# Will this change to a Trainium2 kernel pass its check?

The kernel runs 3 model parts in a row (bitnet, griffin, tinyllama) on the 8 cores of one Trainium2 chip. It is written with Tile and Bass and kept as a source tree under src/, which a build step joins into one file. The check builds it, runs it in the instruction-level simulator with the race detector on, and compares the outputs with a reference. The source before the change passes.

## The change

~~~diff
--- a/src/common/consts.py
+++ b/src/common/consts.py
@@ -12,6 +12,7 @@
     "eps": ("fix", 2304, [128, 1], F32),
     "one": ("fix", 2336, [128, 1], F32),
     "lnhalf": ("fix", 2368, [128, 1], F32),
+    "zero": ("fix", 6080, [128, 16]),
 }
 EPS = 1e-6
 def make(f):
@@ -30,9 +31,10 @@
             for k in (3, 5, 7):
                 nc.gpsimd.wait_ge(f.pool.sem, n)
                 n = f.pool.up(nc.gpsimd.affine_select(out=c.parity[:, odd, :], in_=c.parity[:, odd, :], pattern=[[0, 128]], compare_op=OP.not_equal, fill=0.0, base=-(k - odd), channel_multiplier=1))
+        f.dve.up(nc.vector.memset(c.zero[:], 0.0))
         f.dve.up(nc.vector.memset(c.eps[:], EPS))
         f.dve.up(nc.vector.memset(c.one[:], 1.0))
         n = f.dve.up(nc.vector.memset(c.lnhalf[:], -0.6931471805599453))
-        s.finish(f.dve, n, c.eps, c.one, c.lnhalf)
+        s.finish(f.dve, n, c.eps, c.one, c.lnhalf, c.zero)
         s.finish(f.pool, f.pool.at, c.ident, c.ones, c.causal, c.ones32, c.parity)
 
--- a/src/common/frame.py
+++ b/src/common/frame.py
@@ -15,5 +15,5 @@
         self.gathers = 0
     def place(self, prefix, table):
         return self.arena.place_all(prefix, table)
-ORDERED = {mybir.EngineType.PE, mybir.EngineType.Activation, mybir.EngineType.DVE, mybir.EngineType.SP}
+ORDERED = {mybir.EngineType.PE, mybir.EngineType.Activation, mybir.EngineType.DVE, mybir.EngineType.Pool}
 
--- /dev/null
+++ b/src/common/warm.py
@@ -0,0 +1,10 @@
+from src.common.lines import section
+def spin(f, s, count, bank):
+    zero, out = f.consts.zero, f.banks[bank]
+    for _ in range(count):
+        inst = f.nc.tensor.matmul(out[:], lhsT=f.consts.ident[:], rhs=zero[:, :1].broadcast_to([128, 512]), start=True, stop=True)
+    s.finish(f.pe, f.pe.up(inst), zero, f.consts.ident, out)
+def wait(f, name, count, bank=7):
+    with section(f, f"warm_{name}") as s:
+        spin(f, s, count, bank)
+
--- a/src/schedule.py
+++ b/src/schedule.py
@@ -2,7 +2,7 @@
 from src.bitnet import loads as bitnet_loads
 from src.bitnet.config import SPEC as BITNET_SPEC
 from src.bitnet.plan import BACK, FRONT, WEIGHTS
-from src.common import consts, vectors
+from src.common import consts, vectors, warm
 from src.common.exchange import gather
 from src.common.frame import ORDERED
 from src.griffin import branches, gates, prepare
@@ -42,6 +42,7 @@
     f.stream.load("bitnet_heads", bitnet_loads.heads(f, w))
     consts.make(f)
     f.ids.read_all()
+    warm.wait(f, "start", 16)
     vectors.turn(f, True)
     lift.run(f, m, w)
     mixed = [t[:] for t in (m.mixG0, m.mixG1, m.mixG2, m.mixG3)]
@@ -63,6 +64,7 @@
         for landing, z in ((b.zG0, b.z0), (b.zG1, b.z1), (b.zG2, b.z2)):
             wire.send(landing[:], z[:], EACH)
         wire.send(b.stats[:], b.row[:1, :], ROW)
+    warm.wait(f, "z", 6)
     low, high = b.remG[:64, 1:9, :], b.remG[64:, 0:8, :]
     with gather(f, [b.hidG0[:], b.hidG1[:], b.hidG2[:], low, high]) as wire:
         gate_up.run(f, b, w, hidden[2:], lower + griffin_loads.gate_r(f, gw))
@@ -71,6 +73,7 @@
         wire.send(low, b.rem[:64, :], EACH)
         wire.send(high, b.rem[:64, :], EACH)
     prepare.run(f, g)
+    warm.wait(f, "hid", 8)
     with gather(f, [g.xG0[:], g.xG1[:], g.stats[:]]) as wire:
         down.run(f, b, w, g, griffin_loads.branches(f, gw) + griffin_loads.gate_i(f, gw))
         wire.send(g.xG0[:], g.z0[:], EACH)
@@ -79,35 +82,40 @@
 def griffin(f, b, g, w, e, t, tw):
     hidden = griffin_loads.hidden(f, w)
     k, v = tiny_loads.past(f, e)
+    warm.wait(f, "x0", 14, bank=6)
     with gather(f, [g.uG0[:], g.uG1[:]]) as wire:
         branches.run(f, g, w, griffin_loads.out(f, w) + hidden[:1])
         wire.send(g.uG0[:], g.u0[:], EACH)
         wire.send(g.uG1[:], g.u1[:], EACH)
-    tiny_prepare.mask(f, e)
     back = f.place("bitnet_back", hand_back.PLAN)
-    own, shared = hand_back.landings(f)
-    with gather(f, [own[:], shared[:]]) as wire:
-        hand_back.turn(f, b, back)
-        wire.send(own[:], back.own[:], WHOLE)
-        wire.send(shared[:], back.shared[:], WHOLE)
+    hand_back.turn(f, b, back)
+    warm.wait(f, "u", 14)
     with gather(f, [g.mG0[:], g.mG1[:]]) as wire:
         gates.run(f, g, w, hidden[1:2] + [k])
         wire.send(g.mG0[:], g.m0[:], EACH)
         wire.send(g.mG1[:], g.m1[:], EACH)
-    hand_back.store(f, own, shared)
+    tiny_prepare.mask(f, e)
+    warm.wait(f, "m", 36)
     with gather(f, [g.zG0[:], g.zG1[:], g.stats[:]]) as wire:
         griffin_mix_out.run(f, g, w, (b.y0, b.y1), hidden[2:])
         wire.send(g.zG0[:], g.zb0[:], EACH)
         wire.send(g.zG1[:], g.zb1[:], EACH)
         wire.send(g.stats[:], g.row[:1, :], ROW)
     tiny_prepare.turn_keys(f, e, (0, 1, 2), (0, 1, 2))
+    own, shared = hand_back.landings(f)
+    with gather(f, [own[:], shared[:]]) as wire:
+        wire.send(own[:], back.own[:], WHOLE)
+        wire.send(shared[:], back.shared[:], WHOLE)
+    warm.wait(f, "z1", 18)
     landings = [x[:] for x in (g.hidG0, g.hidG1, g.hidG2, g.hidG3)]
     with gather(f, landings) as wire:
         griffin_gate_up.run(f, g, w, griffin_loads.down(f, w) + tiny_loads.keys_values(f, tw) + tiny_loads.queries(f, tw))
         for landing, hid in zip(landings, (g.hid0, g.hid1, g.hid2, g.hid3)):
             wire.send(landing, hid[:], EACH)
+    hand_back.store(f, own, shared)
     tiny_prepare.turn_keys(f, e, (3, 4, 5, 6), (1, 2, 3, 5))
     tiny_prepare.rotation(f, t)
+    warm.wait(f, "hid2", 18)
     with gather(f, [t.xG[:], e.stats[:]]) as wire:
         griffin_down.run(f, g, w, e, [v] + tiny_loads.out(f, tw))
         wire.send(t.xG[:], e.z[:], "R p j t -> S p R j t")
@@ -119,6 +127,7 @@
         griffin_back.turn(f, g, back)
         wire.send(own[:], back.own[:], WHOLE)
     tiny_prepare.turn_keys(f, e, (7, 8, 9, 10, 11), (5, 6, 7, 5, 6))
+    warm.wait(f, "x3", 8)
     griffin_back.store(f, own)
 def tinyllama(f, e, t, w):
     t = t.__class__({**vars(t), **vars(e)})
~~~

## Review

The diff moves hand_back.turn, hand_back.landings and hand_back.store within griffin() of src/schedule.py, and adds tile zero and bank 6 or 7 writes. Which lines of src/ define or use hand_back, ORDERED, the banks and the finish and up helpers that these rely on?

~~~text
$ grep -rnE 'hand_back|ORDERED|banks|def (finish|up|section|gather|place|place_all|landings|turn|store)\b|"fix"' src
src/griffin/gates.py:9:        outs = [bank[:, :256] for bank in f.banks[:4]]
src/griffin/gates.py:19:            f.act.up(nc.scalar.activation(out=out[:, j % 2, :], in_=f.banks[j][:, :256], func=ACT.Tanh, bias=half[:, j % 2 : j % 2 + 1], scale=0.5))
src/griffin/gates.py:20:        s.finish(f.act, f.act.at, g.half_r, g.half_i, *f.banks[:4])
src/griffin/down.py:12:        outs = f.banks[0][:, :256], f.banks[4][:, :256]
src/griffin/down.py:24:            s.finish(f.dve, n, f.banks[4 * i], g.x1, y)
src/griffin/down.py:28:        squares_row(f, s, [[(0, t.sq[:, i, :], y[:, TOKENS - NEXT :]) for i, y in enumerate(ys)]], t.row, NEXT, f.banks[5], [t.sq])
src/griffin/mix_out.py:10:        outs = f.banks[4][:, :256], f.banks[5][:, :256]
src/griffin/mix_out.py:20:            s.finish(f.dve, n, f.banks[4 + i], residual[i])
src/griffin/mix_out.py:24:        squares_row(f, s, [[(0, g.sq[:, i, :], g.x1[:, i, :]) for i in (0, 1)]], g.row, 256, f.banks[6], [g.sq])
src/griffin/plan.py:3:    "diag": ("fix", 3200, [128, 2, 4, 128]),
src/griffin/plan.py:5:    "soft": ("fix", 5248, [128, 2], F32),
src/griffin/plan.py:6:    "half_r": ("fix", 5280, [128, 2], F32),
src/griffin/plan.py:7:    "half_i": ("fix", 5312, [128, 2], F32),
src/griffin/plan.py:8:    "bsum": ("fix", 5344, [128, 2], F32),
src/griffin/plan.py:10:    "tmp": ("fix", 5376, [128, 2], F32),
src/griffin/branches.py:12:        outs = [bank[:, :256] for bank in f.banks[:4]]
src/griffin/branches.py:17:        nc.scalar.wait_ge(f.pe.sem, spread(f, [(f.banks[7][:, :256], c.ones32[:], (0, 256))], g.stats))
src/griffin/branches.py:18:        normed = inverse_root(f, g.rbc[:], f.banks[7][:, :256], WIDTH)
src/griffin/branches.py:20:        s.finish(f.act, normed, f.banks[7], c.eps)
src/griffin/branches.py:29:            n = f.dve.up(nc.vector.tensor_tensor(out=g.branch[:, i, :], in0=f.banks[2 + i][:, :256], in1=g.rbc[:], op=OP.mult))
src/griffin/branches.py:30:            s.finish(f.dve, n, f.banks[2 + i])
src/griffin/branches.py:36:    nc, bank, u = f.nc, f.banks[4 + i], (g.u0, g.u1)[i]
src/griffin/branches.py:38:    n = f.dve.up(nc.vector.tensor_tensor(out=g.p[:, i, 3:259], in0=f.banks[i][:, :256], in1=g.rbc[:], op=OP.mult))
src/griffin/branches.py:39:    s.finish(f.dve, n, f.banks[i])
src/griffin/hand_back.py:6:def turn(f, g, t):
src/griffin/hand_back.py:9:            turn_back(f, s, y[:], 128, f.banks[1 + i], t.own[:, :, 128 * i : 128 * (i + 1)])
src/griffin/hand_back.py:12:def store(f, own):
src/griffin/gate_up.py:11:        outs = [bank[:, :256] for bank in f.banks]
src/griffin/gate_up.py:34:    at = f.dve.up(nc.vector.tensor_tensor(out=t[:], in0=f.banks[i][:, :256], in1=g.rbc[:], op=OP.mult))
src/griffin/gate_up.py:37:    at = f.dve.up(nc.vector.tensor_tensor(out=v[:], in0=f.banks[4 + i][:, :256], in1=g.rbc[:], op=OP.mult))
src/griffin/gate_up.py:42:    s.finish(f.dve, at, out, t, gel, v, g.rbc, f.banks[i], f.banks[4 + i])
src/schedule.py:1:from src.bitnet import attend, down, gate_up, hand_back, lift, mix_out
src/schedule.py:7:from src.common.frame import ORDERED
src/schedule.py:11:from src.griffin import hand_back as griffin_back
src/schedule.py:35:    with f.tc.manual_schedule(engines=ORDERED):
src/schedule.py:87:    back = f.place("bitnet_back", hand_back.PLAN)
src/schedule.py:88:    own, shared = hand_back.landings(f)
src/schedule.py:90:        hand_back.turn(f, b, back)
src/schedule.py:97:    hand_back.store(f, own, shared)
src/common/arena.py:5:    "fix": 6144,
(136 lines in all)
~~~

The result names src/common/arena.py:5 with "fix": 6144 and fixed tiles in src/griffin/plan.py, and src/schedule.py:35 passes ORDERED to manual_schedule; it was cut at 40 of 136 lines, so not all bank users are shown. What stands in src/schedule.py around the hunks, and in what order do the gathers and hand_back calls run?

~~~text
$ cat -n src/schedule.py | sed -n '20,99p'
20	from src.tinyllama import prepare as tiny_prepare
21	from src.tinyllama import qkv, residual
22	from src.tinyllama.config import SPEC as TINYLLAMA_SPEC
23	from src.tinyllama.config import TOKENS as LAST
24	from src.tinyllama.plan import EARLY, LATE
25	from src.tinyllama.plan import WEIGHTS as TINYLLAMA_WEIGHTS
26	SPECS = {**BITNET_SPEC, **GRIFFIN_SPEC, **TINYLLAMA_SPEC}
27	EACH = "R p c -> S p R c"
28	ROW = "R p c -> S (R p) c"
29	WHOLE = "R p t c -> S R p t c"
30	def run(f):
31	    m, b, w = f.place("front", FRONT), f.place("back", BACK), f.place("bitnet_w", WEIGHTS)
32	    g, gw = f.place("griffin", GRIFFIN), f.place("griffin_w", GRIFFIN_WEIGHTS)
33	    e, t, tw = f.place("early", EARLY), f.place("late", LATE), f.place("tinyllama_w", TINYLLAMA_WEIGHTS)
34	    f.vectors = f.place("vector", vectors.PLAN)
35	    with f.tc.manual_schedule(engines=ORDERED):
36	        bitnet(f, m, b, w, g, gw)
37	        griffin(f, b, g, gw, e, t, tw)
38	        tinyllama(f, e, t, tw)
39	def bitnet(f, m, b, w, g, gw):
40	    out, hidden, lower = bitnet_loads.out_weights(f, w), bitnet_loads.gate_weights(f, w), bitnet_loads.down_weights(f, w)
41	    f.stream.load("bitnet_tokens", bitnet_loads.tokens(f, m) + [vectors.first_load(f)] + bitnet_loads.tables(f, m), engine=f.nc.scalar)
42	    f.stream.load("bitnet_heads", bitnet_loads.heads(f, w))
43	    consts.make(f)
44	    f.ids.read_all()
45	    vectors.turn(f, True)
46	    lift.run(f, m, w)
47	    mixed = [t[:] for t in (m.mixG0, m.mixG1, m.mixG2, m.mixG3)]
48	    with gather(f, mixed) as wire:
49	        attend.first(f, m, w, bitnet_loads.own_columns(f, m) + out)
50	        rides = ([vectors.rest_load(f)], hidden[:2], [], [])
51	        for i in (1, 2, 3, 4):
52	            if i == 4:
53	                mix_out.early(f, m, w, 0)
54	                mix_out.early(f, m, w, 1)
55	            attend.step(f, m, w, i, rides[i - 1])
56	            wire.send(mixed[i - 1], (m.mix0, m.mix1, m.mix2, m.mix3)[i - 1][:], EACH)
57	    lift.turn_own(f, m)
58	    vectors.turn(f, False)
59	    down.clear_repeats(f, w)
60	    with gather(f, [b.zG0[:], b.zG1[:], b.zG2[:], b.stats[:]]) as wire:
61	        mix_out.early(f, m, w, 2)
62	        mix_out.last(f, m, b, w)
63	        for landing, z in ((b.zG0, b.z0), (b.zG1, b.z1), (b.zG2, b.z2)):
64	            wire.send(landing[:], z[:], EACH)
65	        wire.send(b.stats[:], b.row[:1, :], ROW)
66	    low, high = b.remG[:64, 1:9, :], b.remG[64:, 0:8, :]
67	    with gather(f, [b.hidG0[:], b.hidG1[:], b.hidG2[:], low, high]) as wire:
68	        gate_up.run(f, b, w, hidden[2:], lower + griffin_loads.gate_r(f, gw))
69	        for landing, hid in ((b.hidG0, b.hid0), (b.hidG1, b.hid1), (b.hidG2, b.hid2)):
70	            wire.send(landing[:], hid[:], EACH)
71	        wire.send(low, b.rem[:64, :], EACH)
72	        wire.send(high, b.rem[:64, :], EACH)
73	    prepare.run(f, g)
74	    with gather(f, [g.xG0[:], g.xG1[:], g.stats[:]]) as wire:
75	        down.run(f, b, w, g, griffin_loads.branches(f, gw) + griffin_loads.gate_i(f, gw))
76	        wire.send(g.xG0[:], g.z0[:], EACH)
77	        wire.send(g.xG1[:], g.z1[:], EACH)
78	        wire.send(g.stats[:], g.row[:1, :], ROW)
79	def griffin(f, b, g, w, e, t, tw):
80	    hidden = griffin_loads.hidden(f, w)
81	    k, v = tiny_loads.past(f, e)
82	    with gather(f, [g.uG0[:], g.uG1[:]]) as wire:
83	        branches.run(f, g, w, griffin_loads.out(f, w) + hidden[:1])
84	        wire.send(g.uG0[:], g.u0[:], EACH)
85	        wire.send(g.uG1[:], g.u1[:], EACH)
86	    tiny_prepare.mask(f, e)
87	    back = f.place("bitnet_back", hand_back.PLAN)
88	    own, shared = hand_back.landings(f)
89	    with gather(f, [own[:], shared[:]]) as wire:
90	        hand_back.turn(f, b, back)
91	        wire.send(own[:], back.own[:], WHOLE)
92	        wire.send(shared[:], back.shared[:], WHOLE)
93	    with gather(f, [g.mG0[:], g.mG1[:]]) as wire:
94	        gates.run(f, g, w, hidden[1:2] + [k])
95	        wire.send(g.mG0[:], g.m0[:], EACH)
96	        wire.send(g.mG1[:], g.m1[:], EACH)
97	    hand_back.store(f, own, shared)
98	    with gather(f, [g.zG0[:], g.zG1[:], g.stats[:]]) as wire:
99	        griffin_mix_out.run(f, g, w, (b.y0, b.y1), hidden[2:])
~~~

Lines 87 to 97 show the old order: turn and both sends in one gather, then gates, then store; the new order separates turn from the sends by two gathers. Which address ranges do the placed tables give, and where does the back tile of hand_back lie relative to them and to zero at 6080?

~~~text
$ grep -rnE ': \("(back|turn|own|fix|[a-z_0-9]+)", [0-9]+, \[|^PLAN|^    "[a-z]+": [0-9]+,' src/bitnet
src/bitnet/plan.py:3:    "x0": ("stem", 0, [128, 2560]),
src/bitnet/plan.py:4:    "x1": ("stem", 5120, [128, 2560]),
src/bitnet/plan.py:5:    "x2": ("stem", 10240, [128, 2560]),
src/bitnet/plan.py:6:    "hT": ("stem", 15360, [128, 20, 320]),
src/bitnet/plan.py:7:    "junk": ("work", 0, [128, 2560]),
src/bitnet/plan.py:8:    "cs": ("work", 5120, [128, 2, 3, 64]),
src/bitnet/plan.py:9:    "css": ("work", 6656, [128, 2, 3, 128]),
src/bitnet/plan.py:10:    "turns": ("work", 8192, [128, 2, 320]),
src/bitnet/plan.py:11:    "ss": ("work", 9472, [128, 4], F32),
src/bitnet/plan.py:12:    "rs": ("work", 9504, [128, 4], F32),
src/bitnet/plan.py:13:    "xo": ("work", 9536, [128, 3, 256]),
src/bitnet/plan.py:14:    "xs": ("work", 11072, [128, 2, 128]),
src/bitnet/plan.py:15:    "xT": ("work", 12736, [128, 800]),
src/bitnet/plan.py:16:    "k": ("pair", 5120, [128, 320]),
src/bitnet/plan.py:17:    "vT": ("pair", 5760, [128, 320]),
src/bitnet/plan.py:18:    "v": ("pair", 6400, [128, 3, 128]),
src/bitnet/plan.py:32:    "x1": ("work", 0, [128, 800], F32),
src/bitnet/plan.py:33:    "z0": ("work", 3200, [128, 320]),
src/bitnet/plan.py:34:    "z1": ("work", 3840, [128, 320]),
src/bitnet/plan.py:35:    "z2": ("work", 4480, [128, 160]),
src/bitnet/plan.py:36:    "sq": ("work", 4800, [128, 800]),
src/bitnet/plan.py:37:    "rbc": ("work", 6400, [128, 320], F32),
src/bitnet/plan.py:38:    "rem": ("work", 9600, [128, 320]),
src/bitnet/plan.py:39:    "y0": ("work", 10240, [128, 320]),
src/bitnet/plan.py:40:    "y1": ("work", 10880, [128, 320]),
src/bitnet/plan.py:41:    "y2": ("work", 11520, [128, 160]),
src/bitnet/plan.py:42:    "stats": ("last", 16384, [8, 480], F32),
src/bitnet/plan.py:43:    "row": ("last", 18304, [8, 480], F32),
src/bitnet/plan.py:44:    "zG0": ("stem", 0, [128, 8, 320]),
src/bitnet/plan.py:45:    "zG1": ("stem", 5120, [128, 8, 320]),
src/bitnet/plan.py:46:    "zG2": ("stem", 10240, [128, 8, 160]),
src/bitnet/plan.py:47:    "remG": ("wide", 15360, [128, 9, 320]),
src/bitnet/plan.py:56:    "wkv0": ("front", 0, [128, 10, 256]),
src/bitnet/plan.py:57:    "wkv1": ("front", 5120, [128, 10, 256]),
src/bitnet/plan.py:58:    "wg0": ("deep", 0, [128, 8, 496]),
src/bitnet/plan.py:59:    "wu0": ("deep", 7936, [128, 8, 368]),
src/bitnet/plan.py:60:    "wg1": ("deep", 13824, [128, 8, 496]),
src/bitnet/plan.py:61:    "wu1": ("deep", 21760, [128, 8, 368]),
src/bitnet/plan.py:62:    "wg2": ("deep", 27648, [128, 4, 496]),
src/bitnet/plan.py:63:    "wu2": ("deep", 31616, [128, 4, 368]),
(42 lines in all)
~~~

Lines 87 to 97 of src/schedule.py place hand_back.PLAN under bitnet_back and src/common/arena.py:5 names the area fix. How does the arena turn an area, an offset and a shape into bytes, and does it release or check overlapping tiles?

~~~text
$ cat -n src/common/arena.py | sed -n '1,60p'
1	from concourse import mybir
2	BF16, F32 = mybir.dt.bfloat16, mybir.dt.float32
3	BYTES = {BF16: 2, F32: 4}
4	SIZES = {
5	    "fix": 6144,
6	    "stem": 28160,
7	    "front": 32768,
8	    "work": 14336,
9	    "wide": 21120,
10	    "side": 16384,
11	    "pair": 16384,
12	    "deep": 34816,
13	    "tail": 21504,
14	    "last": 21184,
15	}
16	def _starts():
17	    out, at = {}, 0
18	    for zone, size in SIZES.items():
19	        out[zone] = at
20	        at += size
21	    return out, at
22	STARTS, TOTAL = _starts()
23	class Arena:
24	    def __init__(self, nc, stack):
25	        self.nc = nc
26	        self.base = (nc.sbuf_base + 31) // 32 * 32
27	        stack.enter_context(nc.sbuf_tensor("arena", [128, TOTAL + 32], mybir.dt.uint8))
28	        self.banks = [nc.alloc_psum_tensor(f"bank{i}", [128, 512], F32) for i in range(8)]
29	    def place(self, name, zone, at, shape, dtype=BF16):
30	        size = BYTES[dtype]
31	        for n in shape[1:]:
32	            size *= n
33	        assert at % 32 == 0 and at + size <= SIZES[zone], f"{name}: {at} + {size} is past the end of {zone}"
34	        return self.nc.alloc_sbuf_tensor_at(name, list(shape), dtype, offset=self.base + STARTS[zone] + at)
35	    def place_all(self, prefix, table):
36	        return Places({name: self.place(f"{prefix}_{name}", *row) for name, row in table.items()})
37	class Places:
38	    def __init__(self, tensors):
39	        self.__dict__.update(tensors)
40	def narrow(bank, cols):
41	    return bank[:, : cols // 2].bitcast(BF16)
~~~

The results answered in part: src/common/arena.py:29-34 multiplies the shape beyond the partitions by bytes and checks only that the offset is a multiple of 32 and the tile stays within its zone, so zero takes 6080 to 6112 of 6144; bitnet_back was not in the plan lines shown. Which zone and bytes does hand_back.PLAN of src/bitnet/hand_back.py, imported at src/schedule.py:1, give to own and shared?

~~~text
$ cat -n src/bitnet/hand_back.py | sed -n '1,50p'
1	from src.common.lines import section
2	from src.common.tokens import turn_back
3	PLAN = {"own": ("work", 0, [64, 5, 256]), "shared": ("work", 2560, [32, 5, 128])}
4	def landings(f):
5	    nc = f.nc
6	    return (nc.dram_tensor("bitnet_own", [8, 64, 5, 256], f.outs[0].dtype, addr_space="Shared"), nc.dram_tensor("bitnet_shared", [8, 32, 5, 128], f.outs[0].dtype, addr_space="Shared"))
7	def turn(f, b, t):
8	    with section(f, "bitnet_back") as s:
9	        turn_back(f, s, b.y0[:], 64, f.banks[4], t.own[:, :, 0:128])
10	        turn_back(f, s, b.y1[:], 64, f.banks[5], t.own[:, :, 128:256])
11	        turn_back(f, s, b.y2[:], 32, f.banks[6], t.shared[:])
12	        s.finish(f.pe, f.pe.at, b.y0, b.y1, b.y2)
13	        s.finish(f.act, f.act.at, t.own, t.shared)
14	def store(f, own, shared):
15	    out = f.outs[0]
16	    for r in range(8):
17	        f.nc.sync.dma_start(out=out[:, 256 * r : 256 * (r + 1)].rearrange("(n p) c -> p n c", p=64), in_=own[r])
18	        rows, at = slice(160 * (r % 2), 160 * (r % 2 + 1)), 2048 + 128 * (r // 2)
19	        f.nc.sync.dma_start(out=out[rows, at : at + 128].rearrange("(n p) c -> p n c", p=32), in_=shared[r])
~~~

The result shows own at work 0 to 2560 and shared at work 2560 to 3840 (5*128*2 = 1280), read late by the moved sends. src/griffin/plan.py:3-10 showed fix tiles. Which tiles of src/griffin/plan.py lie in work below 3840, and does any end beyond fix 6080?

~~~text
$ cat -n src/griffin/plan.py | sed -n '1,60p'
1	from src.common.arena import F32
2	PLAN = {
3	    "diag": ("fix", 3200, [128, 2, 4, 128]),
4	    "stats": ("last", 20160, [8, 256], F32),
5	    "soft": ("fix", 5248, [128, 2], F32),
6	    "half_r": ("fix", 5280, [128, 2], F32),
7	    "half_i": ("fix", 5312, [128, 2], F32),
8	    "bsum": ("fix", 5344, [128, 2], F32),
9	    "row": ("last", 18240, [8, 256], F32),
10	    "tmp": ("fix", 5376, [128, 2], F32),
11	    "z0": ("work", 4864, [128, 256]),
12	    "z1": ("work", 5376, [128, 256]),
13	    "sq": ("work", 3840, [128, 2, 256]),
14	    "rbc": ("work", 5888, [128, 256], F32),
15	    "p": ("work", 6912, [128, 2, 260]),
16	    "u0": ("work", 7968, [128, 256]),
17	    "u1": ("work", 8480, [128, 256]),
18	    "side": ("work", 8992, [128, 2, 256]),
19	    "m0": ("work", 0, [128, 256]),
20	    "m1": ("work", 512, [128, 256]),
21	    "zb0": ("work", 1024, [128, 256]),
22	    "zb1": ("work", 1536, [128, 256]),
23	    "x1": ("work", 11840, [128, 2, 256], F32),
24	    "branch": ("tail", 15360, [128, 2, 256], F32),
25	    "keep": ("tail", 15360, [128, 2, 256], F32),
26	    "rest": ("tail", 17408, [128, 2, 256], F32),
27	    "open": ("tail", 19456, [128, 2, 256], F32),
28	    "feed": ("wide", 16384, [128, 2, 256], F32),
29	    "trail": ("wide", 18432, [128, 2, 256], F32),
30	    "yy0": ("work", 4864, [128, 256]),
31	    "yy1": ("work", 5376, [128, 256]),
32	}
33	for _j in (0, 1):
34	    PLAN[f"xG{_j}"] = ("pair", 4096 * _j, [128, 8, 256])
35	    PLAN[f"uG{_j}"] = ("pair", 8192 + 4096 * _j, [128, 8, 256])
36	    PLAN[f"mG{_j}"] = ("pair", 4096 * _j, [128, 8, 256])
37	    PLAN[f"zG{_j}"] = ("pair", 8192 + 4096 * _j, [128, 8, 256])
38	    for _i, _n in enumerate(("t", "gel", "v")):
39	        PLAN[f"{_n}{_j}"] = ("tail", 15360 + 1024 * (3 * _j + _i), [128, 256], F32)
40	for _j in range(4):
41	    PLAN[f"hid{_j}"] = ("work", (2048, 2560, 3072, 0)[_j], [128, 256])
42	    PLAN[f"hidG{_j}"] = ("wide", 4096 * _j, [128, 8, 256])
43	WEIGHTS = {
44	    "wu": ("last", 0, 2, 256),
45	    "wy": ("last", 8192, 2, 256),
46	    "wr": ("stem", 19968, 2, 256),
47	    "wi": ("stem", 0, 2, 256),
48	    "wo": ("stem", 8192, 2, 256),
49	    "wmg": ("front", 0, 2, 512),
50	    "wmu": ("front", 16384, 2, 512),
51	    "wmd": ("side", 0, 4, 256),
52	}
53	WEIGHTS = {f"{n}{j}": (zone, at + 16 * cols * j, [128, 8, cols]) for n, (zone, at, count, cols) in WEIGHTS.items() for j in range(count)}
~~~

The fix tiles printed so far end at 5376 + 8 = 5384, below zero at 6080; not all tables were shown. The result opens the main hazard: m0, m1, zb0, zb1 at work 0 to 2048 lie on own. Further hazards: hid0 to hid3 over own and shared, banks 6 and 7, SP leaving ORDERED, store waits. Who writes m0 and zb0, and what do send, finish and section do?

~~~text
$ grep -rnE 'g\.m0|g\.zb0|def (section|finish|up|send|gather|__enter__|__exit__|turn_back)\b|wait_ge\(.*(gather|wire|rsem|recv)|ORDERED|banks\[[67]\]|hidG0|class ' src
src/griffin/gates.py:27:    u, m = (g.u0, g.u1)[i], (g.m0, g.m1)[i]
src/griffin/down.py:10:    nc, ys, landed = f.nc, (g.yy0, g.yy1), (g.hidG0, g.hidG1, g.hidG2, g.hidG3)
src/griffin/mix_out.py:17:        for i, z in enumerate((g.zb0, g.zb1)):
src/griffin/mix_out.py:24:        squares_row(f, s, [[(0, g.sq[:, i, :], g.x1[:, i, :]) for i in (0, 1)]], g.row, 256, f.banks[6], [g.sq])
src/griffin/branches.py:17:        nc.scalar.wait_ge(f.pe.sem, spread(f, [(f.banks[7][:, :256], c.ones32[:], (0, 256))], g.stats))
src/griffin/branches.py:18:        normed = inverse_root(f, g.rbc[:], f.banks[7][:, :256], WIDTH)
src/griffin/branches.py:20:        s.finish(f.act, normed, f.banks[7], c.eps)
src/schedule.py:7:from src.common.frame import ORDERED
src/schedule.py:35:    with f.tc.manual_schedule(engines=ORDERED):
src/schedule.py:67:    with gather(f, [b.hidG0[:], b.hidG1[:], b.hidG2[:], low, high]) as wire:
src/schedule.py:69:        for landing, hid in ((b.hidG0, b.hid0), (b.hidG1, b.hid1), (b.hidG2, b.hid2)):
src/schedule.py:95:        wire.send(g.mG0[:], g.m0[:], EACH)
src/schedule.py:100:        wire.send(g.zG0[:], g.zb0[:], EACH)
src/schedule.py:104:    landings = [x[:] for x in (g.hidG0, g.hidG1, g.hidG2, g.hidG3)]
src/common/ids.py:1:class Ids:
src/common/tokens.py:2:def turn_back(f, s, chunk, rows, bank, out):
src/common/arena.py:23:class Arena:
src/common/arena.py:37:class Places:
src/common/lines.py:2:class Line:
src/common/lines.py:5:    def up(self, inst, by=1):
src/common/lines.py:9:class Section:
src/common/lines.py:12:    def finish(self, line, value, *tensors):
src/common/lines.py:15:def section(f, name):
src/common/frame.py:6:class Frame:
src/common/frame.py:18:ORDERED = {mybir.EngineType.PE, mybir.EngineType.Activation, mybir.EngineType.DVE, mybir.EngineType.SP}
src/common/stream.py:3:class Stream:
src/common/vectors.py:40:    nc, v, bank = f.nc, f.vectors, f.banks[7]
src/common/exchange.py:3:class Wire:
src/common/exchange.py:6:    def send(self, landing, source, pattern):
src/common/exchange.py:11:def gather(f, landings):
src/build.py:43:class Module:
src/build.py:112:            self.edit(n.lineno, line.index(n.name.encode(), line.index(b"class " if isinstance(n, ast.ClassDef) else b"def ", n.col_offset) + 4), n.name, self.prefix + n.name)
src/bitnet/down.py:18:            x = (b.hidG0, b.hidG1, b.hidG2)[i][:, k, :] if i < 3 else b.remG[:, 2 * k + 1, :]
src/bitnet/down.py:32:        s.finish(f.pe, f.pe.at, w.wd0, w.wd1, w.wd2, w.wd3, b.hidG0, b.hidG1, b.hidG2, b.remG)
src/bitnet/rope.py:38:    view = narrow(f.banks[7], 384).rearrange("p (t e) -> p t e", t=3)
src/bitnet/rope.py:39:    f.act.up(nc.scalar.copy(out=m.vT[:], in_=f.banks[6][:, :320]))
src/bitnet/rope.py:40:    s.finish(f.act, f.act.at, f.banks[6])
src/bitnet/rope.py:49:    s.finish(f.dve, f.dve.at, m.v, m.rs, f.banks[7])
src/bitnet/lift.py:30:        s.finish(f.pe, f.pe.at, *x, c.ident, w.wkv0, w.wkv1, f.banks[3], f.banks[6], m.hT)
src/bitnet/hand_back.py:11:        turn_back(f, s, b.y2[:], 32, f.banks[6], t.shared[:])
(46 lines in all)
~~~

The result names src/griffin/gates.py:27 for m0 and m1, src/griffin/mix_out.py:17 for zb0 and zb1, and src/common/exchange.py:3-11 for send and gather; the bodies of section and finish are in src/common/lines.py. On which engine does a send stand, on what does it wait, and who waits for its completion?

~~~text
$ cat -n src/common/exchange.py | sed -n '1,50p'
1	from contextlib import contextmanager
2	GROUP = [list(range(8))]
3	class Wire:
4	    def __init__(self, cc):
5	        self.cc, self.sems = cc, iter(cc.sems)
6	    def send(self, landing, source, pattern):
7	        sem = next(self.sems)
8	        inc = self.cc.remote_dma_broadcast_einops(landing, source, remote_sem=sem, repeat=pattern)
9	        self.cc.wait_inc(sem, inc, acquire=[landing])
10	@contextmanager
11	def gather(f, landings):
12	    f.gathers += 1
13	    with f.tc.collective(replica_groups=GROUP, shared_outs=landings, sems=len(landings), stream=f.gathers % 2) as cc:
14	        yield Wire(cc)
~~~

The result shows send as remote_dma_broadcast_einops with wait_inc acquiring the landing, and a stream number from the count of gathers, which the move of a gather shifts; the sender's engine was not shown. What do the libraries say of manual_schedule engines, and how do they detect a read of bytes that another tensor has since taken?

~~~text
$ grep -rnE 'def manual_schedule|def remote_dma_broadcast_einops|def wait_inc|def collective\b|another tensor|other tensor|[Ss]tale|uninit|unwritten|overwritten|owner|clobber' lib/concourse
(library or docs, not printed)
~~~

The result left the detection of stale reads unshown and pointed to lib/concourse/tile_rust.pyi:667 for manual_schedule. The diff replaces SP with Pool in the engines passed there. What does that place say of engines that are listed or left out, and of dependencies on bytes that several tensors share?

~~~text
$ cat -n lib/concourse/tile_rust.pyi | sed -n '664,743p'
(library or docs, not printed)
~~~

Line 667 shows only an optional set of engines, so what listing Pool or omitting SP decides stays open, as does dependency tracking over shared bytes. src/griffin/gates.py:27 binds m to m0 and m1 and src/griffin/mix_out.py:17 binds z to zb0 and zb1. On which engine and after which waits do those sections write m and z?

~~~text
$ grep -rnE '(out=m\[|out=z\[|[(, ]m\[:|[(, ]z\[:|finish\(.*[ (](m|z|u|out|own|hid)[,)]|g\.hid[0-3]|section\(|def )' src/griffin
src/griffin/gates.py:6:def run(f, g, w, rides):
src/griffin/gates.py:8:    with section(f, "griffin_gates") as s:
src/griffin/gates.py:24:def one(f, g, s, i, opened):
src/griffin/gates.py:46:    at = f.dve.up(nc.vector.tensor_tensor(out=m[:], in0=trail, in1=g.side[:, i, :], op=OP.mult))
src/griffin/gates.py:48:    s.finish(f.dve, at, u, m, g.keep, g.rest, g.open, g.feed, g.trail, g.side)
src/griffin/down.py:9:def run(f, g, w, t, rides):
src/griffin/down.py:11:    with section(f, "griffin_down") as s:
src/griffin/feed.py:1:def feed(f, out, w, chunk, landed, first, last):
src/griffin/mix_out.py:7:def run(f, g, w, residual, rides):
src/griffin/mix_out.py:9:    with section(f, "griffin_wo") as s:
src/griffin/mix_out.py:22:            n = f.act.up(nc.scalar.activation(out=z[:], in_=g.x1[:, i, :], func=ACT.Copy, scale=col(f, "griffin_g_m", i)))
src/griffin/mix_out.py:23:            s.finish(f.act, n, z)
src/griffin/branches.py:8:def run(f, g, w, rides):
src/griffin/branches.py:10:    with section(f, "griffin_branches") as s:
src/griffin/branches.py:35:def convolve(f, g, s, i, ready):
src/griffin/branches.py:47:    s.finish(f.act, n, u, bank, g.bsum)
src/griffin/prepare.py:5:def run(f, g):
src/griffin/prepare.py:8:    with section(f, "griffin_prepare") as s:
src/griffin/loads.py:1:def piece(f, t, name, j, count):
src/griffin/loads.py:3:def pieces(f, tensors, name):
src/griffin/loads.py:5:def branches(f, w):
src/griffin/loads.py:8:def gate_r(f, w):
src/griffin/loads.py:10:def gate_i(f, w):
src/griffin/loads.py:12:def out(f, w):
src/griffin/loads.py:14:def hidden(f, w):
src/griffin/loads.py:17:def down(f, w):
src/griffin/hand_back.py:4:def landing(f):
src/griffin/hand_back.py:6:def turn(f, g, t):
src/griffin/hand_back.py:7:    with section(f, "griffin_back") as s:
src/griffin/hand_back.py:12:def store(f, own):
src/griffin/gate_up.py:8:def run(f, g, w, rides):
src/griffin/gate_up.py:10:    with section(f, "griffin_gate") as s:
src/griffin/gate_up.py:29:def leave(f, g, s, i, ready):
src/griffin/gate_up.py:32:    out = (g.hid0, g.hid1, g.hid2, g.hid3)[i]
src/griffin/gate_up.py:42:    s.finish(f.dve, at, out, t, gel, v, g.rbc, f.banks[i], f.banks[4 + i])
~~~

The result shows m written on f.dve at src/griffin/gates.py:46 and z on f.act at src/griffin/mix_out.py:22, both inside sections ahead of the moved sends; waits of gates were not shown. What do the pages say of tensors placed with alloc_sbuf_tensor_at on shared bytes, of reads after another tensor wrote, and of manual_schedule?

~~~text
$ grep -rnE 'alloc_sbuf_tensor_at|another tensor|other tensor|manual_schedule|(share|overlap).*(bytes|address|memory)' docs
(library or docs, not printed)
~~~

The last result says that tensors which alloc_sbuf_tensor_at puts on shared bytes under different names count as aliases (not those for which a kernel builds its own SBTensorHandle), and that with done= critical sections Tile orders accesses to aliases outside a section's body and at its edges; and that inside a manual_schedule region each listed engine issues in the written order. With the moved sends reading own after m and z were written, does the check report a bad read?

## Verdict

1. The change separates hand_back.turn from its sends: gates and griffin mix_out now run between them (src/schedule.py hunk).
2. own lies at work 0 to 2560 (src/bitnet/hand_back.py:3). m0, m1, zb0 and zb1 lie at work 0, 512, 1024 and 1536, 512 bytes each (src/griffin/plan.py:19-22), so together they cover own from 0 to 2048 on its 64 partitions.
3. Before, the sends stood in the gather at src/schedule.py:89-92, ahead of gates, so the send of own was written ahead of the writes of m0.
4. Now m is written on f.dve (src/griffin/gates.py:46) and z on f.act (src/griffin/mix_out.py:22), each finished in its section, before the send of own. Tile's documented alias rule, for critical sections with done= and tensors that alloc_sbuf_tensor_at puts on shared bytes under different names, orders accesses outside a section's body and at its edges, so a data race is unlikely; the order is simply the wrong one. The send then reads bytes that belong to m0, m1, zb0 and zb1.
5. shared, at 2560 to 3840, meets hid1 at 2560 and hid2 at 3072, whose gate_up section follows the sends; the alias rule likely orders this.
6. zero ends at 6112 of 6144 (src/common/arena.py:5), above the griffin tile tmp ending at 5384; other fix tiles were not all seen.
7. Open, weighed lower: SP leaving ORDERED, the shifted gather stream number, warm writes to banks 6 and 7, and the waits for the stores.
8. The read of own weighs most and likely ends in a bad read.

Forecast: bad read.

## The check

~~~text
tile_stack_bitnet_griffin_tinyllama.py: 43 modules, 1590 lines
E   concourse.bass_interp.WorkerFailure: Worker process crashed during simulation: 1 (exit code 1), 2 (exit code 1), 3 (exit code 1), 4 (exit code 1), 6 (exit code 1), 7 (exit code 1)
E   Worker 1 raised RuntimeError: Attempt to read data for sbuf tensor timed_kernel/bitnet_back_own_1665 (id: 212) accessed memory that's potentially conflicting with
E     - timed_kernel/griffin_m0_200 (debug: Some(OpDebugInfo(OpDebugInfoData { op_name: None, tensorizer_id: None, filename: Some("tile_stack_bitnet_griffin_tinyllama.py"), lineno: Some(37), bass_funcname: Some("common_arena__Arena.place"), kernel_name: Some("test_tile_stack_bitnet_griffin_tinyllama:timed_kernel"), 
E     - timed_kernel/griffin_m1_201 (debug: Some(OpDebugInfo(OpDebugInfoData { op_name: None, tensorizer_id: None, filename: Some("tile_stack_bitnet_griffin_tinyllama.py"), lineno: Some(37), bass_funcname: Some("common_arena__Arena.place"), kernel_name: Some("test_tile_stack_bitnet_griffin_tinyllama:timed_kernel"), 
E     - timed_kernel/griffin_zb0_202 (debug: Some(OpDebugInfo(OpDebugInfoData { op_name: None, tensorizer_id: None, filename: Some("tile_stack_bitnet_griffin_tinyllama.py"), lineno: Some(37), bass_funcname: Some("common_arena__Arena.place"), kernel_name: Some("test_tile_stack_bitnet_griffin_tinyllama:timed_kernel"), 
E     - timed_kernel/griffin_zb1_203 (debug: Some(OpDebugInfo(OpDebugInfoData { op_name: None, tensorizer_id: None, filename: Some("tile_stack_bitnet_griffin_tinyllama.py"), lineno: Some(37), bass_funcname: Some("common_arena__Arena.place"), kernel_name: Some("test_tile_stack_bitnet_griffin_tinyllama:timed_kernel"), 
E    [len(self.mem_ids) = 214]
E   caused by RuntimeError: in instruction I-2013: OpDebugInfo(OpDebugInfoData { op_name: None, tensorizer_id: None, filename: Some("tile_stack_bitnet_griffin_tinyllama.py"), lineno: Some(223), bass_funcname: Some("common_exchange__Wire.send"), kernel_name: Some("test_tile_stack_bitnet_griffin_tinyllama:timed_kernel"), 
E   (The other workers' errors are in this exception's `raised`, and on stderr.)
1 failed
~~~

## Finding the cause

The run ended with a read of bitnet_back_own that found bytes of griffin_m0, griffin_m1, griffin_zb0 and griffin_zb1, sent from Wire.send. A place for own (2560 bytes per partition) that stays free from hand_back.turn to the later sends would keep its bytes. Which zones and offsets do the tiles of the tinyllama plan take?

~~~text
$ grep -rnE '\("(fix|stem|front|work|wide|side|pair|deep|tail|last)", |PLAN\[|WEIGHTS|EARLY|LATE' src/tinyllama/plan.py
2:EARLY = {
3:    "stats": ("fix", 5408, [8, 48], F32),
4:    "row": ("fix", 5600, [8, 48], F32),
5:    "z": ("fix", 5792, [128, 2, 48]),
6:    "mask": ("fix", 5984, [128, 2, 24]),
7:    "sq": ("last", 19264, [128, 2, 48]),
8:    "k": ("deep", 0, [128, 24, 320]),
9:    "v": ("deep", 15360, [128, 24, 320]),
10:    "kT": ("tail", 0, [128, 12, 640]),
11:    "x": ("front", 14176, [64, 256]),
13:LATE = {
14:    "xG": ("front", 0, [128, 8, 2, 48]),
15:    "mixG": ("front", 1536, [128, 4, 8, 24]),
16:    "yG": ("front", 3072, [64, 8, 256]),
17:    "rbc": ("front", 7168, [128, 24], F32),
18:    "qn": ("front", 7264, [128, 4, 24]),
19:    "kvn": ("front", 7456, [128, 24]),
20:    "q": ("front", 7520, [128, 6, 96]),
21:    "k2": ("front", 8672, [128, 24]),
22:    "v2": ("front", 8736, [24, 64]),
23:    "p0": ("front", 8992, [128, 664]),
24:    "p1": ("front", 10336, [128, 664]),
25:    "pT": ("front", 11680, [128, 5, 192]),
26:    "pTn": ("front", 13600, [24, 192]),
27:    "mix": ("front", 13984, [128, 4, 24]),
28:    "y": ("front", 14688, [64, 256]),
29:    "part": ("front", 15200, [128, 8], F32),
30:    "peak": ("front", 15232, [128, 2], F32),
31:    "total": ("front", 15264, [128, 2], F32),
32:    "inv": ("front", 15296, [128, 2], F32),
33:    "rot": ("front", 15360, [128, 128]),
35:WEIGHTS = {
36:    "wq0": ("last", 0, [128, 8, 512]),
37:    "wq1": ("last", 8192, [128, 8, 512]),
38:    "wkv": ("deep", 30720, [128, 16, 128]),
39:    "wo": ("front", 24576, [128, 16, 256]),
~~~

The result shows no tinyllama tile of those tables in stem, work, wide, side or pair, and EARLY mask ending at 5984 + 96 = 6080, where zero begins. src/griffin/plan.py shows wo from 8192 to 16384 and wr from 19968 in stem, with a gap between. Which bitnet tiles lie in that stem gap or in other candidate places?

~~~text
$ cat -n src/bitnet/plan.py | sed -n '1,80p'
1	from src.common.arena import F32
2	FRONT = {
3	    "x0": ("stem", 0, [128, 2560]),
4	    "x1": ("stem", 5120, [128, 2560]),
5	    "x2": ("stem", 10240, [128, 2560]),
6	    "hT": ("stem", 15360, [128, 20, 320]),
7	    "junk": ("work", 0, [128, 2560]),
8	    "cs": ("work", 5120, [128, 2, 3, 64]),
9	    "css": ("work", 6656, [128, 2, 3, 128]),
10	    "turns": ("work", 8192, [128, 2, 320]),
11	    "ss": ("work", 9472, [128, 4], F32),
12	    "rs": ("work", 9504, [128, 4], F32),
13	    "xo": ("work", 9536, [128, 3, 256]),
14	    "xs": ("work", 11072, [128, 2, 128]),
15	    "xT": ("work", 12736, [128, 800]),
16	    "k": ("pair", 5120, [128, 320]),
17	    "vT": ("pair", 5760, [128, 320]),
18	    "v": ("pair", 6400, [128, 3, 128]),
19	}
20	for _b in (0, 1):
21	    for _i, _n in enumerate(("swap", "t1", "t2", "q")):
22	        FRONT[f"{_n}{_b}"] = ("pair", 2560 * _b + 640 * _i, [128, 320])
23	    FRONT[f"p{_b}"] = ("pair", 7168 + 1408 * _b, [128, 704])
24	    FRONT[f"pT{_b}"] = ("pair", 9984 + 1152 * _b, [128, 576])
25	    FRONT[f"peak{_b}"] = ("pair", 14848 + 96 * _b, [128, 4], F32)
26	    FRONT[f"sum{_b}"] = ("pair", 14880 + 96 * _b, [128, 4], F32)
27	    FRONT[f"inv{_b}"] = ("pair", 14912 + 96 * _b, [128, 4], F32)
28	for _h in range(4):
29	    FRONT[f"mix{_h}"] = ("pair", 12288 + 640 * _h, [128, 320])
30	    FRONT[f"mixG{_h}"] = ("wide", 5120 * _h, [128, 8, 320])
31	BACK = {
32	    "x1": ("work", 0, [128, 800], F32),
33	    "z0": ("work", 3200, [128, 320]),
34	    "z1": ("work", 3840, [128, 320]),
35	    "z2": ("work", 4480, [128, 160]),
36	    "sq": ("work", 4800, [128, 800]),
37	    "rbc": ("work", 6400, [128, 320], F32),
38	    "rem": ("work", 9600, [128, 320]),
39	    "y0": ("work", 10240, [128, 320]),
40	    "y1": ("work", 10880, [128, 320]),
41	    "y2": ("work", 11520, [128, 160]),
42	    "stats": ("last", 16384, [8, 480], F32),
43	    "row": ("last", 18304, [8, 480], F32),
44	    "zG0": ("stem", 0, [128, 8, 320]),
45	    "zG1": ("stem", 5120, [128, 8, 320]),
46	    "zG2": ("stem", 10240, [128, 8, 160]),
47	    "remG": ("wide", 15360, [128, 9, 320]),
48	}
49	for _j in range(3):
50	    BACK[f"hid{_j}"] = ("work", 7680 + 640 * _j, [128, 320])
51	    BACK[f"hidG{_j}"] = ("wide", 5120 * _j, [128, 8, 320])
52	for _b in (0, 1):
53	    for _i, _n in enumerate(("g", "g2", "u")):
54	        BACK[f"{_n}{_b}"] = ("pair", 1280 * (3 * _b + _i), [128, 320], F32)
55	WEIGHTS = {
56	    "wkv0": ("front", 0, [128, 10, 256]),
57	    "wkv1": ("front", 5120, [128, 10, 256]),
58	    "wg0": ("deep", 0, [128, 8, 496]),
59	    "wu0": ("deep", 7936, [128, 8, 368]),
60	    "wg1": ("deep", 13824, [128, 8, 496]),
61	    "wu1": ("deep", 21760, [128, 8, 368]),
62	    "wg2": ("deep", 27648, [128, 4, 496]),
63	    "wu2": ("deep", 31616, [128, 4, 368]),
64	    "wd3": ("tail", 18432, [128, 4, 384]),
65	}
66	for _i in range(4):
67	    WEIGHTS[f"wq{_i}"] = ("front", 10240 + 5120 * _i, [128, 10, 256])
68	    WEIGHTS[f"wo{_i}"] = ("side", 3840 * _i, [128, 5, 384])
69	for _j in range(3):
70	    WEIGHTS[f"wd{_j}"] = ("tail", 6144 * _j, [128, 8, 384])
~~~

In that table hT, from 15360 in stem, is the one bitnet tile seen on the gap 16384 to 19968; griffin wo ends at 8192 + 2 * 4096 = 16384 and wr begins at 19968. Which lines of src/ name the zone stem in any table, and where are hT and STARTS used?

~~~text
$ grep -rnE '"stem"|hT\b|arena\.place|f\.place\(|alloc_sbuf|STARTS|bitnet_back' src
src/griffin/plan.py:46:    "wr": ("stem", 19968, 2, 256),
src/griffin/plan.py:47:    "wi": ("stem", 0, 2, 256),
src/griffin/plan.py:48:    "wo": ("stem", 8192, 2, 256),
src/schedule.py:31:    m, b, w = f.place("front", FRONT), f.place("back", BACK), f.place("bitnet_w", WEIGHTS)
src/schedule.py:32:    g, gw = f.place("griffin", GRIFFIN), f.place("griffin_w", GRIFFIN_WEIGHTS)
src/schedule.py:33:    e, t, tw = f.place("early", EARLY), f.place("late", LATE), f.place("tinyllama_w", TINYLLAMA_WEIGHTS)
src/schedule.py:34:    f.vectors = f.place("vector", vectors.PLAN)
src/schedule.py:90:    back = f.place("bitnet_back", hand_back.PLAN)
src/schedule.py:124:    back = f.place("griffin_back", griffin_back.PLAN)
src/common/arena.py:6:    "stem": 28160,
src/common/arena.py:22:STARTS, TOTAL = _starts()
src/common/arena.py:34:        return self.nc.alloc_sbuf_tensor_at(name, list(shape), dtype, offset=self.base + STARTS[zone] + at)
src/common/arena.py:36:        return Places({name: self.place(f"{prefix}_{name}", *row) for name, row in table.items()})
src/common/frame.py:17:        return self.arena.place_all(prefix, table)
src/common/consts.py:20:    c = f.consts = f.place("const", PLAN)
src/bitnet/plan.py:3:    "x0": ("stem", 0, [128, 2560]),
src/bitnet/plan.py:4:    "x1": ("stem", 5120, [128, 2560]),
src/bitnet/plan.py:5:    "x2": ("stem", 10240, [128, 2560]),
src/bitnet/plan.py:6:    "hT": ("stem", 15360, [128, 20, 320]),
src/bitnet/plan.py:44:    "zG0": ("stem", 0, [128, 8, 320]),
src/bitnet/plan.py:45:    "zG1": ("stem", 5120, [128, 8, 320]),
src/bitnet/plan.py:46:    "zG2": ("stem", 10240, [128, 8, 160]),
src/bitnet/lift.py:26:                inst = nc.vector.tensor_tensor(out=m.hT[:, k0 : k0 + kn, t0 : t0 + n], in0=view[:, :kn, :n], in1=gain, op=OP.mult)
src/bitnet/lift.py:30:        s.finish(f.pe, f.pe.at, *x, c.ident, w.wkv0, w.wkv1, f.banks[3], f.banks[6], m.hT)
src/bitnet/lift.py:32:        s.finish(f.dve, f.dve.at, m.hT, m.ss, m.sum0, m.sum1, f.vectors.first_cols, *f.banks[:3])
src/bitnet/lift.py:60:            inst = nc.tensor.matmul(f.banks[3 + 3 * j][:, :320], lhsT=t[:, k % 10, 128 * j : 128 * (j + 1)], rhs=m.hT[:, k, :], start=k == 0, stop=k == 19)
src/bitnet/hand_back.py:8:    with section(f, "bitnet_back") as s:
src/bitnet/attend.py:18:        inst = f.nc.tensor.matmul(bank[:, :320], lhsT=t[:, k % 10, at : at + 128], rhs=m.hT[:, k, :], start=k == 0, stop=k == 19)
src/bitnet/attend.py:20:    s.finish(f.pe, n, *halves, m.hT, bank)
~~~

The 29 lines printed name every tile with the zone stem in src/: with wo ending at 16384 and wr beginning at 19968, hT is the one other tile on the gap, and its printed uses lie in lift and attend of bitnet. Does the kernel pass once own lies at stem 16384 to 18944?

The message names a read of bitnet_back_own in Wire.send that finds bytes last written through griffin_m0, griffin_m1, griffin_zb0 and griffin_zb1. src/bitnet/hand_back.py:3 puts own at work 0 to 2560, and src/griffin/plan.py:19-22 puts those four tiles at work 0 to 2048. The change keeps hand_back.turn before gates but moves wire.send(own[:], back.own[:], WHOLE) in src/schedule.py behind griffin_mix_out. So turn writes own, src/griffin/gates.py:46 writes m0 and m1 over it, src/griffin/mix_out.py:22 writes zb0 and zb1 over it, and the send reads the remains. The moved sends set it off. shared, at work 2560 to 3840, is free of those four tiles and is sent ahead of griffin_gate_up, which writes hid1 and hid2.

~~~diff
--- a/src/bitnet/hand_back.py
+++ b/src/bitnet/hand_back.py
@@ -1,6 +1,6 @@
 from src.common.lines import section
 from src.common.tokens import turn_back
-PLAN = {"own": ("work", 0, [64, 5, 256]), "shared": ("work", 2560, [32, 5, 128])}
+PLAN = {"own": ("stem", 16384, [64, 5, 256]), "shared": ("work", 2560, [32, 5, 128])}
 def landings(f):
     nc = f.nc
     return (nc.dram_tensor("bitnet_own", [8, 64, 5, 256], f.outs[0].dtype, addr_space="Shared"), nc.dram_tensor("bitnet_shared", [8, 32, 5, 128], f.outs[0].dtype, addr_space="Shared"))
~~~

The kernel likely passes: own then keeps its bytes from turn to the send, since 16384 + 2560 = 18944 lies below wr at 19968 and above the end of wo at 16384, and hT was last named in the bitnet attention. A second fault from the other parts of the change remains possible.

~~~text
tile_stack_bitnet_griffin_tinyllama.py: 43 modules, 1590 lines
Relative error of output 0 in the simulator: 6.139e-03
Relative error of output 1 in the simulator: 7.781e-03
Relative error of output 2 in the simulator: 7.734e-03
1 passed
~~~

## Why

The change leaves hand_back.turn ahead of gates but moves the send of back.own in src/schedule.py behind griffin_mix_out. In src/bitnet/hand_back.py, own lay at work 0 to 2560, and src/griffin/plan.py places m0, m1, zb0 and zb1 at work 0 to 2048. Between turn and send, src/griffin/gates.py:46 writes m0 and m1, and src/griffin/mix_out.py:22 writes zb0 and zb1. Worker 1's error, at an instruction from Wire.send, is a read of bitnet_back_own that names those four tensors. With own alone moved to stem 16384 and the rest of the change kept, the check passed.

In this kernel the check passed where the send of own was written ahead of gates, or where own lay apart from those four tiles; it failed where their writes came between turn and send on its bytes.

Read before the verdict: src/schedule.py:20-99, src/common/arena.py:1-60, src/bitnet/hand_back.py:1-50, src/griffin/plan.py:1-60, src/common/exchange.py:1-50, lib/concourse/tile_rust.pyi:664-743.
